# Will this change to a Trainium2 kernel pass its check?

The kernel runs 3 model parts in a row (bertb, ebf, cerebras) on the 8 cores of one Trainium2 chip. It is written with Tile and Bass and kept as a source tree under src/, which a build step joins into one file. The check builds it, runs it in the instruction-level simulator with the race detector on, and compares the outputs with a reference. The source before the change passes.

## The change

~~~diff
--- a/src/bertb/ffn.py
+++ b/src/bertb/ffn.py
@@ -96,20 +96,18 @@
             if h == 23 or (h % 6 == 5 and i == ORDER[1]):
                 op.then_inc(s.pe, 1)
     return n._replace(pe=n.pe + 29, act=n.act + 24)
-def norm_m(k, n):
+def norm_m(k, n, i, pe):
     nc, s, t = k.nc, k.s, k.t
+    m = TILES[i][1]
+    col = lambda c: t["stat"][0:m, 16 * i + c : 16 * i + c + 1]
+    ps, tmp = pair(k, 4 + 2 * i, m), t["tmp"][0:m, i, :]
     nc.vector.wait_ge(s.first["bcast"], 32)
-    for o, i in enumerate(ORDER):
-        m = TILES[i][1]
-        dve, pool = n.dve + 5 * o, n.pool + 2 * o
-        col = lambda c: t["stat"][0:m, 16 * i + c : 16 * i + c + 1]
-        ps, tmp = pair(k, 4 + 2 * i, m), t["tmp"][0:m, i, :]
-        nc.vector.wait_ge(s.pe, n.pe - 1 + o)
-        norm.stats(nc, s, dve, pool, ps, t["stat"], m, 16 * i, EPS, t["par"], shift=False)
-        nc.vector.wait_ge(s.dve, dve + 3)
-        nc.vector.scalar_tensor_tensor(halves(tmp), ps, col(norm.MEAN), halves(t["gm_bm"][0:m, 0, :]), ALU.subtract, ALU.mult).then_inc(s.dve, 1)
-        nc.vector.wait_ge(s.dve, dve + 4)
-        nc.vector.wait_ge(s.pool, pool + 2)
-        nc.vector.scalar_tensor_tensor(t["y0"][0:m, i, :], tmp, col(norm.RSTD), t["gm_bm"][0:m, 1, :], ALU.mult, ALU.add).then_inc(s.dve, 1)
-    return n._replace(dve=n.dve + 10, pool=n.pool + 4)
+    nc.vector.wait_ge(s.pe, pe)
+    norm.stats(nc, s, n.dve, n.pool, ps, t["stat"], m, 16 * i, EPS, t["par"], shift=False)
+    nc.vector.wait_ge(s.dve, n.dve + 3)
+    nc.vector.scalar_tensor_tensor(halves(tmp), ps, col(norm.MEAN), halves(t["gm_bm"][0:m, 0, :]), ALU.subtract, ALU.mult).then_inc(s.dve, 1)
+    nc.vector.wait_ge(s.dve, n.dve + 4)
+    nc.vector.wait_ge(s.pool, n.pool + 2)
+    nc.vector.scalar_tensor_tensor(t["y0"][0:m, i, :], tmp, col(norm.RSTD), t["gm_bm"][0:m, 1, :], ALU.mult, ALU.add).then_inc(s.dve, 1)
+    return n._replace(dve=n.dve + 5, pool=n.pool + 2)
 
--- a/src/ebf/attend.py
+++ b/src/ebf/attend.py
@@ -2,6 +2,7 @@
 from src.common import stream
 from src.common.mm import accumulate
 from src.common.types import ACT, ALU, AX
+from src.ebf import conv
 from src.ebf.config import HEAD, HEADS, LOC
 def rows_of(tensor, head):
     return tensor[64 * (head % 2) : 64 * (head % 2) + 64]
@@ -37,47 +38,69 @@
     ).then_inc(att["ex"], 1)
 def turn(k, n, h):
     nc, att, t = k.nc, k.s.att, k.t
+    copied = "rc" if h % 2 else "mx"
     nc.tensor.wait_ge(att["ex"], ATT["ex"] + h + 1)
     if h >= 2:
-        nc.tensor.wait_ge(att["mx"], ATT["mx"] + h - 1)
+        nc.tensor.wait_ge(att[copied], ATT[copied] + h // 2)
     for g in range(6):
         op = nc.tensor.transpose(k.arena.bank16(4 + h % 2, 128, 128, 128 * g), t["prob"][:, h % 2, 128 * g : 128 * g + 128], t["ident"][:])
     op.then_inc(att["st"], 1)
-    nc.vector.wait_ge(att["st"], ATT["st"] + h + 1)
+def copy(k, n, h):
+    engine = k.nc.scalar if h % 2 else k.nc.vector
+    att, t = k.s.att, k.t
+    engine.wait_ge(att["st"], ATT["st"] + h + 1)
     if h >= 2:
-        nc.vector.wait_ge(att["av"], ATT["av"] + h - 1)
-    nc.vector.tensor_copy(t["probT"][:, h % 2].rearrange("p g q -> p (g q)"), k.arena.bank16(4 + h % 2, 128, 768)).then_inc(att["mx"], 1)
+        engine.wait_ge(att["av"], ATT["av"] + h - 1)
+    dst, src = t["probT"][:, h % 2].rearrange("p g q -> p (g q)"), k.arena.bank16(4 + h % 2, 128, 768)
+    if h % 2:
+        k.nc.scalar.copy(dst, src).then_inc(att["rc"], 1)
+    else:
+        k.nc.vector.tensor_copy(dst, src).then_inc(att["mx"], 1)
 def product(k, n, h):
     nc, s, att, t = k.nc, k.s, k.s.att, k.t
     if h in (0, 6):
         nc.tensor.wait_ge(s.rx[f"val{h // 6}"], 16)
-    nc.tensor.wait_ge(att["mx"], ATT["mx"] + h + 1)
+    copied = "rc" if h % 2 else "mx"
+    nc.tensor.wait_ge(att[copied], ATT[copied] + h // 2 + 1)
     ps = k.arena.bank(6, 128, HEAD, HEAD * h)
     accumulate(nc, ps, [(t["probT"][:, h % 2, g, :], t["value_all"][:, g, HEAD * h : HEAD * h + HEAD]) for g in range(6)]).then_inc(att["av"], 1)
 def emit(k, n):
     nc, s, att, t = k.nc, k.s, k.s.att, k.t
-    nc.tensor.wait_ge(s.dve, n.dve)
     nc.tensor.wait_ge(s.act, n.act)
     nc.vector.memset(t["prob"][96:128], 0.0).then_inc(s.dve, 1)
     nc.scalar.wait_ge(s.dve, n.dve + 1)
+    nc.tensor.wait_ge(s.dve, n.dve + 1)
     score(k, n, 0)
     score(k, n, 1)
     exponential(k, n, 0)
     for h in range(HEADS):
         if h + 1 < HEADS:
             exponential(k, n, h + 1)
-        turn(k, n, h)
         if h + 2 < HEADS:
             score(k, n, h + 2)
+        if h == 1:
+            conv.taps(k, n.pe, n.dve + 1, 0, 7)
+        elif h == 3:
+            conv.taps(k, n.pe + 2, n.dve + 2, 1, 7)
+        elif h == 5:
+            conv.taps(k, n.pe + 3, n.dve + 3, 2, 7)
+        elif h == 7:
+            conv.project(k, n.pe + 4, n.dve + 4, 0, 7)
+        turn(k, n, h)
+        copy(k, n, h)
+        if h == 8:
+            nc.tensor.wait_ge(s.dve, n.dve + 7)
         if h:
             product(k, n, h - 1)
     product(k, n, HEADS - 1)
     sums = t["max_sum"][:, 12:24]
     nc.vector.wait_ge(att["ex"], ATT["ex"] + HEADS)
     nc.vector.reciprocal(sums, sums).then_inc(s.dve, 1)
-    nc.vector.wait_ge(s.dve, n.dve + 2)
+    nc.vector.wait_ge(s.dve, n.dve + 8)
     nc.vector.wait_ge(att["av"], ATT["av"] + HEADS)
     mix = k.arena.bank(6, LOC, 768).rearrange("p (h e) -> p h e", h=HEADS)
-    nc.vector.tensor_tensor(t["mixn"][0:LOC, :].rearrange("p (h e) -> p h e", h=HEADS), mix, sums.unsqueeze(2).broadcast_to([LOC, HEADS, HEAD]), ALU.mult).then_inc(s.dve, 1)
-    return n._replace(pe=n.pe + 2, dve=n.dve + 3)
+    each = sums.unsqueeze(2).broadcast_to([LOC, HEADS, HEAD])
+    nc.vector.tensor_tensor(t["mixn"][0:LOC, :].rearrange("p (h e) -> p h e", h=HEADS), mix, each, ALU.mult).then_inc(s.dve, 1)
+    conv.project(k, n.pe + 6, n.dve + 9, 1, 5)
+    return n._replace(pe=n.pe + 7, dve=n.dve + 12)
 
--- a/src/ebf/conv.py
+++ b/src/ebf/conv.py
@@ -1,46 +1,31 @@
 from src.common import stream
 from src.common.mm import accumulate, cols
-from src.common.types import ACT, ALU
+from src.common.types import ALU
 from src.common.vec import column
 from src.ebf.config import MID, NEAR, TAPS
-def taps(k, n):
+def taps(k, pe, dve, g, bank):
     nc, s, t = k.nc, k.s, k.t
-    nc.tensor.wait_ge(s.dve, n.dve)
-    nc.tensor.wait_ge(s.pool, n.pool)
-    nc.vector.wait_ge(s.act, n.act)
-    for g in range(3):
-        if g == 2:
-            nc.tensor.wait_ge(s.dve, n.dve + 1)
-        for c in range(4 * g, 4 * g + 4):
-            u = t["uT"][:, c, :].rearrange("p (g q) -> p g q", g=3)
-            ps = k.arena.bank(6 + g % 2, 128, MID, MID * (c % 4))
-            op = accumulate(nc, ps, [(t["dg7"][:, c, j, :], u[:, :, j : j + NEAR]) for j in range(TAPS)])
-        op.then_inc(s.pe, 1)
-        nc.vector.wait_ge(s.pe, n.pe + g + 1)
-        chunks = slice(4 * g, 4 * g + 4)
-        a = t["aT"][:, chunks, :].rearrange("p c (g q) -> p c g q", g=3)[:, :, :, 3:37]
-        conv = k.arena.bank(6 + g % 2, 128, 4 * MID).rearrange("p (c g q) -> p c g q", c=4, g=3)
-        nc.vector.tensor_tensor(t["gated"][:, chunks, :].rearrange("p c (g q) -> p c g q", g=3), a, conv, ALU.mult).then_inc(s.dve, 1)
-    return n._replace(pe=n.pe + 3, dve=n.dve + 3)
-def project(k, n):
+    nc.tensor.wait_ge(s.dve, dve)
+    for c in range(4 * g, 4 * g + 4):
+        u = t["uT"][:, c, :].rearrange("p (g q) -> p g q", g=3)
+        op = accumulate(nc, k.arena.bank(bank, 128, MID, MID * (c % 4)), [(t["dg7"][:, c, j, :], u[:, :, j : j + NEAR]) for j in range(TAPS)])
+    op.then_inc(s.pe, 1)
+    nc.vector.wait_ge(s.pe, pe + 1)
+    chunks = slice(4 * g, 4 * g + 4)
+    a = t["aT"][:, chunks, :].rearrange("p c (g q) -> p c g q", g=3)[:, :, :, 3:37]
+    conv = k.arena.bank(bank, 128, 4 * MID).rearrange("p (c g q) -> p c g q", c=4, g=3)
+    nc.vector.tensor_tensor(t["gated"][:, chunks, :].rearrange("p c (g q) -> p c g q", g=3), a, conv, ALU.mult).then_inc(s.dve, 1)
+def project(k, pe, dve, g, bank):
     nc, s, t = k.nc, k.s, k.t
     bias = cols(t["vec"], column("ebf_b_out"), 6)
+    nc.tensor.wait_ge(s.dve, dve)
     for b in range(2):
         stream.arrived(nc.tensor, s, k.u[f"ebf_out{b}"])
-    nc.tensor.wait_ge(s.dve, n.dve)
-    nc.tensor.wait_ge(s.act, n.act)
-    for m in range(6):
-        if m >= 4:
-            nc.tensor.wait_ge(s.act if m % 2 else s.dve, (n.act if m % 2 else n.dve) + m // 2 - 1)
-        ps = k.arena.bank(m % 4, 128, MID)
+    for m in range(3 * g, 3 * g + 3):
         w = lambda c: k.u[f"ebf_out{c // 6}"].tensor[:, c % 6, 128 * m : 128 * m + 128]
-        accumulate(nc, ps, [(w(c), t["gated"][:, c, :]) for c in range(12)]).then_inc(s.pe, 1)
-        dst = t["pairT"][:, 6 + m, :]
-        if m % 2:
-            nc.scalar.wait_ge(s.pe, n.pe + m + 1)
-            nc.scalar.activation(out=dst, in_=ps, func=ACT.Identity, bias=bias[m]).then_inc(s.act, 1)
-        else:
-            nc.vector.wait_ge(s.pe, n.pe + m + 1)
-            nc.vector.tensor_scalar(dst, ps, bias[m], None, ALU.add).then_inc(s.dve, 1)
-    return n._replace(pe=n.pe + 6, dve=n.dve + 3, act=n.act + 3)
+        op = accumulate(nc, k.arena.bank(bank, 128, MID, MID * (m % 3)), [(w(c), t["gated"][:, c, :]) for c in range(12)])
+    op.then_inc(s.pe, 1)
+    nc.vector.wait_ge(s.pe, pe + 1)
+    for m in range(3 * g, 3 * g + 3):
+        nc.vector.tensor_scalar(t["pairT"][:, 6 + m, :], k.arena.bank(bank, 128, MID, MID * (m % 3)), bias[m], None, ALU.add).then_inc(s.dve, 1)
 
--- a/src/ebf/gate.py
+++ b/src/ebf/gate.py
@@ -4,7 +4,7 @@
 from src.common.vec import column
 from src.ebf.config import CH, EPS, LOC
 ORDER = tuple(range(12, 24)) + tuple(range(12))
-SUM_AT = 18
+SUM_AT, VAR_AT = 13, 20
 def up(k, n):
     nc, s, t = k.nc, k.s, k.t
     bias = cols(t["vec"], column("ebf_b_in"), 24)
@@ -12,6 +12,8 @@
         if i == SUM_AT:
             sum_channels(k, n)
             center(k, n)
+        if i == VAR_AT:
+            variance(k, n)
         w = k.u[f"ebf_in{h // 6}"]
         if h % 6 == 0:
             stream.arrived(nc.tensor, s, w)
@@ -22,11 +24,12 @@
             nc.tensor.wait_ge(s.act, n.act)
         ps = k.arena.bank(i % 4, 128, LOC)
         accumulate(nc, ps, [(w.tensor[:, c, 128 * (h % 6) : 128 * (h % 6) + 128], t["hgT"][:, c, :]) for c in range(6)]).then_inc(s.pe, 1)
-        nc.scalar.wait_ge(s.pe, n.pe + i + 1 + (i >= SUM_AT))
+        nc.scalar.wait_ge(s.pe, n.pe + i + 1 + (i >= SUM_AT) + (i >= VAR_AT))
         dst = t["uT"][:, h - 12, :] if h >= 12 else t["aT"][:, h, :]
         nc.scalar.activation(out=dst, in_=ps, func=ACT.Gelu_apprx_tanh, bias=bias[h]).then_inc(s.act, 1)
-    scale(k, n)
-    return n._replace(pe=n.pe + 27, act=n.act + 24, dve=n.dve + 20, pool=n.pool + 1)
+    nc.tensor.wait_ge(s.dve, n.dve + 5)
+    accumulate(nc, k.arena.bank(4, 128, LOC), [(t["ones_f"][0:LOC, :], t["diag_g"][:])]).then_inc(s.pe, 1)
+    return n._replace(pe=n.pe + 27, act=n.act + 24, dve=n.dve + 5, pool=n.pool + 1)
 def sum_channels(k, n):
     k.nc.tensor.wait_ge(k.s.act, n.act + 12)
     ones = k.t["ones"][:, 0:128]
@@ -41,27 +44,31 @@
     nc.vector.tensor_tensor(t["cT"][:], t["uT"][:], everywhere(t["mean_g"][:]), ALU.subtract).then_inc(s.dve, 1)
     nc.vector.wait_ge(s.dve, n.dve + 2)
     nc.vector.tensor_tensor(t["sq"][:], t["cT"][:], t["cT"][:], ALU.mult).then_inc(s.dve, 1)
-def scale(k, n):
+def variance(k, n):
     nc, s, t = k.nc, k.s, k.t
     nc.tensor.wait_ge(s.dve, n.dve + 3)
     var = k.arena.bank(5, LOC, 1)
     accumulate(nc, var, [(t["sq"][:, c, :], t["ones"][:, 0:1]) for c in range(12)]).then_inc(s.pe, 1)
-    nc.vector.wait_ge(s.pe, n.pe + 26)
+    nc.vector.wait_ge(s.pe, n.pe + VAR_AT + 2)
     nc.vector.tensor_scalar(t["var_g"][:, 0:1], var, 1.0 / CH, EPS, ALU.mult, ALU.add).then_inc(s.dve, 1)
     nc.gpsimd.wait_ge(s.dve, n.dve + 4)
     nc.gpsimd.tensor_tensor(t["var_g"][:, 1:2], t["var_g"][:, 0:1], t["par"][0:LOC, 4:5], ALU.pow).then_inc(s.pool, 1)
     nc.vector.wait_ge(s.pool, n.pool + 1)
     nc.vector.tensor_scalar(t["diag_g"][:], t["ident"][0:LOC, 0:LOC], t["var_g"][:, 1:2], None, ALU.mult).then_inc(s.dve, 1)
-    nc.tensor.wait_ge(s.dve, n.dve + 5)
-    rstd = k.arena.bank(4, 128, LOC)
-    accumulate(nc, rstd, [(t["ones_f"][0:LOC, :], t["diag_g"][:])]).then_inc(s.pe, 1)
-    nc.vector.wait_ge(s.pe, n.pe + 27)
-    nc.vector.tensor_tensor(t["cT"][:], t["cT"][:], everywhere(rstd), ALU.mult).then_inc(s.dve, 1)
+def scale(k, n):
+    nc, s, t = k.nc, k.s, k.t
+    nc.vector.wait_ge(s.pe, n.pe)
+    nc.vector.tensor_tensor(t["cT"][:], t["cT"][:], everywhere(k.arena.bank(4, 128, LOC)), ALU.mult).then_inc(s.dve, 1)
     gain, bias = cols(t["vec"], column("ebf_g_s"), 12), cols(t["vec"], column("ebf_b_s"), 12)
-    nc.vector.wait_ge(s.dve, n.dve + 6)
-    for c in range(12):
+    nc.vector.wait_ge(s.dve, n.dve + 1)
+    nc.scalar.wait_ge(s.dve, n.dve + 1)
+    for c in range(7):
         nc.vector.tensor_scalar(t["uT"][:, c, :], t["cT"][:, c, :], gain[c], bias[c], ALU.mult, ALU.add).then_inc(s.dve, 1)
-    nc.vector.wait_ge(s.dve, n.dve + 18)
+    for c in range(7, 12):
+        nc.scalar.activation(out=t["uT"][:, c, :], in_=t["cT"][:, c, :], func=ACT.Identity, bias=bias[c], scale=gain[c]).then_inc(s.act, 1)
+    nc.vector.wait_ge(s.dve, n.dve + 8)
+    nc.vector.wait_ge(s.act, n.act + 5)
     for side, edge in ((2, slice(0, 4)), (3, slice(LOC - 4, LOC))):
         nc.vector.tensor_scalar(t["uT"][:, :, edge], t["uT"][:, :, edge], t["par"][:, side : side + 1], None, ALU.mult).then_inc(s.dve, 1)
+    return n._replace(dve=n.dve + 10, act=n.act + 5)
 
--- a/src/ebf/merge.py
+++ b/src/ebf/merge.py
@@ -8,7 +8,7 @@
     nc, s, t = k.nc, k.s, k.t
     w = k.u["ebf_o"]
     bias = cols(t["vec"], column("ebf_b_o"), 6)
-    nc.tensor.wait_ge(s.dve, n.dve)
+    nc.tensor.wait_ge(s.dve, n.dve - 3)
     for c in range(6):
         op = nc.tensor.transpose(k.arena.bank16(c // 3, 128, LOC, LOC * (c % 3)), t["mixn"][0:LOC, 128 * c : 128 * c + 128], t["ident"][0:LOC, 0:LOC])
         if c % 3 == 2:
--- a/src/ebf/norm_in.py
+++ b/src/ebf/norm_in.py
@@ -5,10 +5,10 @@
 def emit(k, n):
     nc, s, t = k.nc, k.s, k.t
     x = t["y0"][0:LOC, 1, :]
-    nc.vector.wait_ge(s.dve, n.dve - 5)
-    norm.stats(nc, s, n.dve, n.pool, halves(x), t["stat"], LOC, 0, EPS, t["par"])
+    nc.vector.wait_ge(s.dve, n.dve)
+    norm.stats(nc, s, n.dve, n.pool, halves(x), t["stat"], LOC, 16, EPS, t["par"])
     nc.scalar.wait_ge(s.pool, n.pool + 3)
-    norm.normalize(nc, s, t["xhat"][:], x, t["stat"], LOC, 0)
+    norm.normalize(nc, s, t["xhat"][:], x, t["stat"], LOC, 16)
     nc.tensor.wait_ge(s.act, n.act + 1)
     transpose.to_psum(nc, s, k.arena, t["xhat"], t["ident"], LOC, (0, 1))
     nc.vector.wait_ge(s.pe, n.pe + 1)
--- a/src/ebf/plan.py
+++ b/src/ebf/plan.py
@@ -7,12 +7,10 @@
 PE_NORM = before.PE_END
 PE_KEYS = PE_NORM + 2
 PE_VALUES = PE_KEYS + 6
-PE_QUERIES = PE_VALUES + 2
-PE_GATE = PE_QUERIES + 6
-PE_CONV = PE_GATE + 27
-PE_GATE_OUT = PE_CONV + 3
-PE_ATTEND = PE_GATE_OUT + 6
-PE_PROJECT = PE_ATTEND + 2
+PE_GATE = PE_VALUES + 2
+PE_QUERIES = PE_GATE + 27
+PE_ATTEND = PE_QUERIES + 6
+PE_PROJECT = PE_ATTEND + 7
 PE_MERGE = PE_PROJECT + 8
 PE_NORM_M = PE_MERGE + 4
 PE_UP = PE_NORM_M + 2
@@ -50,15 +48,15 @@
             ("key_own", [128, 6, OWN], BF16, 58496),
             ("value_own", [OWN, D], BF16, 59648),
             ("qT", [128, 6, LOC], BF16, 61184),
-            ("x2", [OWN, D], BF16, 62720),
-            ("xhat2", [OWN, D], BF16, 64256),
-            ("h2T", [128, 6, OWN], BF16, 65792),
-            ("hid1T", [128, 12, OWN], BF16, 66944),
+            ("x2", [OWN, D], BF16, 65792),
+            ("xhat2", [OWN, D], BF16, 67328),
+            ("h2T", [128, 6, OWN], BF16, 68864),
+            ("hid1T", [128, 12, OWN], BF16, 70016),
             ("y1", [OWN, D], BF16, 61184),
-            ("hand_all", [128, 8, 6, 32], BF16, 69248),
+            ("hand_all", [128, 8, 6, 32], BF16, 62720),
             ("max_sum", [LOC, 24], F32, 27232),
             ("sel", [LOC, OWN], BF16, 27040),
-            ("ha_own", [128, 6, OWN], BF16, 66944),
+            ("ha_own", [128, 6, OWN], BF16, 68864),
             ("xhat3", [32, D], BF16, 54080),
             ("hand_own", [128, 6, 32], BF16, 58496),
         ],
@@ -68,17 +66,17 @@
     rows = lambda name, r0, r1: ins[f"ebf_w_{name}"][r0:r1, :].rearrange("(k p) n -> p k n", p=128)
     out = [
         Unit("ebf_k", [128, 6, D], by_chunks(w("k", 0, D), 3), PE_VALUES),
-        Unit("ebf_v", [128, 6, D], by_chunks(w("v", 0, D), 3), PE_QUERIES),
-        Unit("ebf_q", [128, 6, D], by_chunks(w("q", 0, D), 3), PE_GATE),
+        Unit("ebf_v", [128, 6, D], by_chunks(w("v", 0, D), 3), PE_GATE),
     ]
-    for b, done in ((2, 6), (3, 12), (0, 18), (1, 25)):
+    for b, done in ((2, 6), (3, 12), (0, 19), (1, 26)):
         out.append(Unit(f"ebf_in{b}", [128, 6, D], by_chunks(w("in", D * b, D * b + D), 3), PE_GATE + done))
-    for b in range(2):
-        out.append(Unit(f"ebf_out{b}", [128, 6, D], by_chunks(rows("out", D * b, D * b + D), 3), PE_ATTEND))
+    out.append(Unit("ebf_q", [128, 6, D], by_chunks(w("q", 0, D), 3), PE_ATTEND))
     for b in range(2):
         window = lambda q: bass.AP(pbpad, pid * -32 + (736 - 256 * (2 - q) + 6 * b * PB), [[1, 40], [PB, 6], [1, D]])
         parts = [(slice(40 * q, 40 * q + 40), window(q)) for q in range(3)]
-        out.append(Unit(f"ebf_bias{b}", [LOC, 6, D], parts[0:2], PE_ATTEND + b + 1, parts[2]))
+        out.append(Unit(f"ebf_bias{b}", [LOC, 6, D], parts[0:2], PE_ATTEND + 2 + 4 * b, parts[2]))
+    for b in range(2):
+        out.append(Unit(f"ebf_out{b}", [128, 6, D], by_chunks(rows("out", D * b, D * b + D), 3), PE_PROJECT))
     out.append(Unit("ebf_o", [128, 6, D], by_chunks(w("o", 0, D), 3), PE_MERGE))
     for b in range(2):
         out.append(Unit(f"ebf_merge{b}", [128, 6, D], by_chunks(rows("merge", D * b, D * b + D), 3), PE_NORM_M))
--- a/src/ebf/project.py
+++ b/src/ebf/project.py
@@ -32,14 +32,14 @@
     nc.vector.tensor_copy(t["ha_own"][:].rearrange("p c (g q) -> p c g q", g=3), t["haT"][:].rearrange("p c (g q) -> p c g q", g=3)[:, :, :, 4:36]).then_inc(s.dve, 1)
     nc.tensor.wait_ge(s.dve, n.dve + 1)
     for b in range(2):
-        ps = pair(k.arena, 4, OWN)[:, b]
+        ps = pair(k.arena, 6, OWN)[:, b]
         part = slice(384 * b, 384 * b + 384)
         accumulate(nc, ps, [(t["ones"][0:1, 0:OWN], t["rows1"][0:1, B_V + 384 * b : B_V + 384 * b + 384])], stop=False)
         accumulate(nc, ps, [(t["ha_own"][:, c, :], w.tensor[:, c, part]) for c in range(6)], start=False).then_inc(s.pe, 1)
     nc.vector.wait_ge(s.pe, n.pe + 1)
-    nc.vector.tensor_copy(t["value_own"][:, 0:384], pair(k.arena, 4, OWN)[:, 0]).then_inc(s.dve, 1)
+    nc.vector.tensor_copy(t["value_own"][:, 0:384], pair(k.arena, 6, OWN)[:, 0]).then_inc(s.dve, 1)
     nc.scalar.wait_ge(s.pe, n.pe + 2)
-    nc.scalar.copy(t["value_own"][:, 384:], pair(k.arena, 4, OWN)[:, 1]).then_inc(s.act, 1)
+    nc.scalar.copy(t["value_own"][:, 384:], pair(k.arena, 6, OWN)[:, 1]).then_inc(s.act, 1)
     return n._replace(pe=n.pe + 2, dve=n.dve + 2, act=n.act + 1)
 def send(k, n):
     nc, s, t = k.nc, k.s, k.t
@@ -62,10 +62,10 @@
     bias = cols(t["vec"], column("ebf_b_q"), 6)
     for m in range(6):
         if m >= 2:
-            nc.tensor.wait_ge(s.dve, n.dve + m - 1)
+            nc.tensor.wait_ge(s.act, n.act + m - 1)
         ps = k.arena.bank(6 + m % 2, 128, LOC)
         accumulate(nc, ps, [(w.tensor[:, c, 128 * m : 128 * m + 128], t["haT"][:, c, :]) for c in range(6)]).then_inc(s.pe, 1)
-        nc.vector.wait_ge(s.pe, n.pe + m + 1)
-        nc.vector.tensor_scalar(t["qT"][:, m, :], ps, bias[m], 0.125, ALU.add, ALU.mult).then_inc(s.dve, 1)
-    return n._replace(pe=n.pe + 6, dve=n.dve + 6)
+        nc.scalar.wait_ge(s.pe, n.pe + m + 1)
+        nc.scalar.activation(out=t["qT"][:, m, :], in_=ps, func=ACT.Identity, bias=bias[m], scale=0.125).then_inc(s.act, 1)
+    return n._replace(pe=n.pe + 6, act=n.act + 6)
 
--- a/src/ebf/taps.py
+++ b/src/ebf/taps.py
@@ -4,8 +4,10 @@
 def gate(k, n):
     k.nc.gpsimd.wait_ge(k.s.dve, n.dve)
     k.nc.gpsimd.wait_ge(k.s.pool, n.pool)
+    b_q = k.t["vec"][:, column("ebf_b_q") : column("ebf_b_q") + 6]
+    k.nc.gpsimd.tensor_scalar(b_q, b_q, 0.125, None, ALU.mult).then_inc(k.s.pool, 1)
     diagonals(k, "dg7", column("ebf_taps"), 7)
-    return n._replace(pool=n.pool + 12)
+    return n._replace(pool=n.pool + 13)
 def merge(k, n):
     mid = k.t["vec"][:, column("ebf_merge_taps") + 12 : column("ebf_merge_taps") + 24]
     k.nc.gpsimd.tensor_scalar(mid, mid, 1.0, None, ALU.add).then_inc(k.s.pool, 1)
--- a/src/schedule.py
+++ b/src/schedule.py
@@ -13,7 +13,7 @@
 from src.common.kernel import Kernel
 from src.common.types import BF16, Counts
 from src.ebf import attend as ebf_attend
-from src.ebf import conv, gate, hand, merge, mlp, norm_in, taps
+from src.ebf import gate, hand, merge, mlp, norm_in, taps
 from src.ebf import load as ebf_load
 from src.ebf import output as ebf_output
 from src.ebf import plan as ebf_plan
@@ -63,28 +63,27 @@
     n = ffn.project(k, n)
     nc.sync.wait_ge(s.pe, n.pe)
     ebf_load.rows(k)
-    stream.load(nc, s, [u for u in k.u.values() if bertb_plan.PE_OUT < u.after <= ebf_plan.PE_CONV])
+    stream.load(nc, s, [u for u in k.u.values() if bertb_plan.PE_OUT < u.after <= ebf_plan.PE_ATTEND])
     n = ffn.norm_a(k, n)
     before_up = n
     ffn.up(k, n)
     n = ffn.down(k, before_up)
-    n = ffn.norm_m(k, n)
-    n = taps.select(k, n)
-    return n
+    n = ffn.norm_m(k, n, 1, bertb_plan.PE_END - 1)
+    return taps.select(k, n)
 def ebf(k, n, pid):
     n = norm_in.emit(k, n)
     n = ebf_project.keys(k, n)
     n = ebf_project.values(k, n)
     ebf_project.send(k, n)
+    n = ffn.norm_m(k, n, 0, bertb_plan.PE_END)
     output.send(k, n)
+    n = gate.up(k, n)
+    n = gate.scale(k, n)
     n = ebf_project.queries(k, n)
-    n = gate.up(k, n)
-    n = conv.taps(k, n)
+    n = ebf_attend.emit(k, n)
     k.nc.sync.wait_ge(k.s.dve, n.dve)
     cer_load.rows(k, pid)
-    stream.load(k.nc, k.s, [u for u in k.u.values() if u.after > ebf_plan.PE_CONV])
-    n = conv.project(k, n)
-    n = ebf_attend.emit(k, n)
+    stream.load(k.nc, k.s, [u for u in k.u.values() if u.after > ebf_plan.PE_ATTEND])
     n = merge.project(k, n)
     n = merge.emit(k, n)
     n = mlp.norm_m(k, n)
~~~

## Review

The change reorders the EBF phase, moves tiles in src/ebf/plan.py and splits norm_m in src/bertb/ffn.py. In src/ebf/plan.py, which tiles lie at which offsets, and what units are loaded with what release counts?

~~~text
$ cat -n src/ebf/plan.py | sed -n '1,80p'
1	from concourse import bass
2	from src.bertb import plan as before
3	from src.common import arena as A
4	from src.common.stream import Unit, by_chunks
5	from src.common.types import BF16, F32
6	from src.ebf.config import D, LOC, MID, OWN
7	PE_NORM = before.PE_END
8	PE_KEYS = PE_NORM + 2
9	PE_VALUES = PE_KEYS + 6
10	PE_QUERIES = PE_VALUES + 2
11	PE_GATE = PE_QUERIES + 6
12	PE_CONV = PE_GATE + 27
13	PE_GATE_OUT = PE_CONV + 3
14	PE_ATTEND = PE_GATE_OUT + 6
15	PE_PROJECT = PE_ATTEND + 2
16	PE_MERGE = PE_PROJECT + 8
17	PE_NORM_M = PE_MERGE + 4
18	PE_UP = PE_NORM_M + 2
19	PE_DOWN = PE_UP + 12
20	PE_HAND = PE_DOWN + 1
21	PE_END = PE_HAND + 1
22	B_V, B_MERGE, B_DOWN = 0, 768, 1536
23	PB = 1552
24	def tensors(arena):
25	    diagonals = A.table(arena, A.DIAG, A.WORK, [("dg7", [128, 12, 7, 128], BF16, 0), ("dg3", [128, 12, 3, 128], BF16, 21504)])
26	    return diagonals | A.table(
27	        arena, A.WORK, A.END,
28	        [
29	            ("rows1", [1, 2304], BF16, 0),
30	            ("mixn", [128, D], BF16, 4608),
31	            ("mixT1", [128, 6, LOC], BF16, 6144),
32	            ("aT", [128, 12, LOC], BF16, 9632),
33	            ("uT", [128, 12, LOC], BF16, 12512),
34	            ("cT", [128, 12, LOC], BF16, 15392),
35	            ("sq", [128, 12, LOC], BF16, 18272),
36	            ("mean_g", [128, LOC], F32, 21152),
37	            ("var_g", [LOC, 2], F32, 21632),
38	            ("diag_g", [LOC, LOC], F32, 27840),
39	            ("gated", [128, 12, MID], BF16, 22112),
40	            ("pairT", [128, 12, MID], BF16, 24576),
41	            ("mT", [128, 12, OWN], BF16, 15392),
42	            ("ones_f", [128, 128], F32, 27328),
43	            ("prob", [128, 2, D], BF16, 29344),
44	            ("probT", [128, 2, 6, 128], BF16, 32416),
45	            ("key_all", [128, 8, 6, OWN], BF16, 35648),
46	            ("value_all", [128, 6, D], BF16, 44864),
47	            ("xhat", [LOC, D], BF16, 54080),
48	            ("haT", [128, 6, LOC], BF16, 55616),
49	            ("hgT", [128, 6, LOC], BF16, 57056),
50	            ("key_own", [128, 6, OWN], BF16, 58496),
51	            ("value_own", [OWN, D], BF16, 59648),
52	            ("qT", [128, 6, LOC], BF16, 61184),
53	            ("x2", [OWN, D], BF16, 62720),
54	            ("xhat2", [OWN, D], BF16, 64256),
55	            ("h2T", [128, 6, OWN], BF16, 65792),
56	            ("hid1T", [128, 12, OWN], BF16, 66944),
57	            ("y1", [OWN, D], BF16, 61184),
58	            ("hand_all", [128, 8, 6, 32], BF16, 69248),
59	            ("max_sum", [LOC, 24], F32, 27232),
60	            ("sel", [LOC, OWN], BF16, 27040),
61	            ("ha_own", [128, 6, OWN], BF16, 66944),
62	            ("xhat3", [32, D], BF16, 54080),
63	            ("hand_own", [128, 6, 32], BF16, 58496),
64	        ],
65	    )
66	def units(ins, pbpad, pid):
67	    w = lambda name, c0, c1: ins[f"ebf_w_{name}"][:, c0:c1].rearrange("(k p) n -> p k n", p=128)
68	    rows = lambda name, r0, r1: ins[f"ebf_w_{name}"][r0:r1, :].rearrange("(k p) n -> p k n", p=128)
69	    out = [
70	        Unit("ebf_k", [128, 6, D], by_chunks(w("k", 0, D), 3), PE_VALUES),
71	        Unit("ebf_v", [128, 6, D], by_chunks(w("v", 0, D), 3), PE_QUERIES),
72	        Unit("ebf_q", [128, 6, D], by_chunks(w("q", 0, D), 3), PE_GATE),
73	    ]
74	    for b, done in ((2, 6), (3, 12), (0, 18), (1, 25)):
75	        out.append(Unit(f"ebf_in{b}", [128, 6, D], by_chunks(w("in", D * b, D * b + D), 3), PE_GATE + done))
76	    for b in range(2):
77	        out.append(Unit(f"ebf_out{b}", [128, 6, D], by_chunks(rows("out", D * b, D * b + D), 3), PE_ATTEND))
78	    for b in range(2):
79	        window = lambda q: bass.AP(pbpad, pid * -32 + (736 - 256 * (2 - q) + 6 * b * PB), [[1, 40], [PB, 6], [1, D]])
80	        parts = [(slice(40 * q, 40 * q + 40), window(q)) for q in range(3)]
~~~

The table gives offsets and sizes in WORK: hand_all would move from 69248 to 62720, x2 to 65792, h2T and ha_own to 68864. Which order does src/schedule.py run the phases in, and where are loads issued?

~~~text
$ cat -n src/schedule.py | sed -n '1,80p'
1	from contextlib import ExitStack
2	from src.bertb import attend, ffn, load, output, project
3	from src.bertb import plan as bertb_plan
4	from src.cerebras import attend as cer_attend
5	from src.cerebras import load as cer_load
6	from src.cerebras import mlp as cer_mlp
7	from src.cerebras import out as cer_out
8	from src.cerebras import output as cer_output
9	from src.cerebras import plan as cer_plan
10	from src.cerebras import project as cer_project
11	from src.common import arena as A
12	from src.common import consts, exchange, sems, stream, vec
13	from src.common.kernel import Kernel
14	from src.common.types import BF16, Counts
15	from src.ebf import attend as ebf_attend
16	from src.ebf import conv, gate, hand, merge, mlp, norm_in, taps
17	from src.ebf import load as ebf_load
18	from src.ebf import output as ebf_output
19	from src.ebf import plan as ebf_plan
20	from src.ebf import project as ebf_project
21	def run(tc, ins, outs):
22	    nc = tc.nc
23	    with ExitStack() as stack:
24	        arena = A.Arena(nc, stack)
25	        t = consts.tensors(arena) | bertb_plan.tensors(arena) | ebf_plan.tensors(arena) | cer_plan.tensors(arena)
26	        shapes = {"y0": [1280, 768], "y1": [768, 768], "y2": [256, 1536], "y1_all": [256, 768], "xpad": [264, 768], "pbpad": [12, ebf_plan.PB]}
27	        dram = {name: nc.dram_tensor(f"{name}_rows", shape, BF16) for name, shape in shapes.items()}
28	        pid = nc.sync.partition_id()
29	        units = stream.place(arena, bertb_plan.units(ins) + ebf_plan.units(ins, dram["pbpad"], pid) + cer_plan.units(ins, pid))
30	        k = Kernel(nc, sems.alloc(tc), t, units, arena, ins, dram)
31	        done = {(k.s.done, i + 1): [dram[f"y{i}"][:]] for i in range(3)}
32	        done[k.s.done, 3] += [x[:] for x in (*t.values(), *(u.tensor for u in units.values()), arena.psum)]
33	        done[k.s.done, 3] += [dram[x][:] for x in ("y1_all", "xpad", "pbpad")]
34	        with tc.tile_critical(name="stack", done=done):
35	            n = bertb(k, pid)
36	            n = ebf(k, n, pid)
37	            cerebras(k, n, pid)
38	        store(tc, outs, dram)
39	def bertb(k, pid):
40	    nc, s, t = k.nc, k.s, k.t
41	    n = Counts()
42	    consts.load_id(nc, s, t)
43	    load.first_act(k)
44	    load.first_sync(k)
45	    n = consts.emit(nc, s, n, t)
46	    load.rows_sync(k)
47	    load.own_sync(k, pid)
48	    vec.load(nc, s, k.ins, t["vec_rows"])
49	    cer_load.columns(k, pid)
50	    ebf_load.position_bias(k)
51	    stream.load(nc, s, [u for u in k.u.values() if u.after <= bertb_plan.PE_OUT])
52	    n = project.frames(k, n)
53	    n = project.emit(k, n)
54	    n = project.half_of_b(k, n)
55	    n = vec.transpose(nc, s, n, k.arena, t["vec_rows"], t["ident"], t["vec"], 0)
56	    n = taps.gate(k, n)
57	    n = attend.emit(k, n)
58	    n = attend.windows_of_a(k, n)
59	    nc.gpsimd.wait_ge(s.att["mv"], len(attend.CHUNKS))
60	    nc.gpsimd.wait_ge(s.pool, n.pool)
61	    exchange.scatter(k, t["recv"][:], t["send"][:].rearrange("p r q -> p (r q)"), "mix0", "R p (S f) -> S p R f")
62	    n = taps.merge(k, n)
63	    n = ffn.project(k, n)
64	    nc.sync.wait_ge(s.pe, n.pe)
65	    ebf_load.rows(k)
66	    stream.load(nc, s, [u for u in k.u.values() if bertb_plan.PE_OUT < u.after <= ebf_plan.PE_CONV])
67	    n = ffn.norm_a(k, n)
68	    before_up = n
69	    ffn.up(k, n)
70	    n = ffn.down(k, before_up)
71	    n = ffn.norm_m(k, n)
72	    n = taps.select(k, n)
73	    return n
74	def ebf(k, n, pid):
75	    n = norm_in.emit(k, n)
76	    n = ebf_project.keys(k, n)
77	    n = ebf_project.values(k, n)
78	    ebf_project.send(k, n)
79	    output.send(k, n)
80	    n = ebf_project.queries(k, n)
~~~

Phases run in the order bertb, ebf, cerebras, and the sync queue issues unit loads split at PE_CONV before the change. Which units and counts does src/bertb/plan.py define, and where do y0 and tmp lie?

~~~text
$ cat -n src/bertb/plan.py | sed -n '1,80p'
1	from concourse import bass
2	from src.bertb.config import D, HALF, LOC, T
3	from src.common import arena as A
4	from src.common.stream import Unit, by_chunks
5	from src.common.types import BF16, F32
6	PAD = T + 8
7	def tensors(arena):
8	    first = [
9	        ("xs", [128, 10, D], BF16, 0),
10	        ("xT", [128, 6, PAD], BF16, 15360),
11	        ("wkqv", [128, 3, 6, 192], BF16, 30816),
12	        ("ka", [128, T], BF16, 42336),
13	        ("kb", [128, T], BF16, 44896),
14	        ("qa", [128, T], BF16, 47456),
15	        ("qbn", [64, PAD], BF16, 50016),
16	        ("qb", [128, 8 * HALF], BF16, 52608),
17	        ("vab", [128, 10, 2, 128], BF16, 54080),
18	        ("recv", [128, 8, LOC], BF16, 59200),
19	        ("rows0", [1, 2112], BF16, 62144),
20	        ("own", [120, 2, D], BF16, 67136),
21	        ("gm_bm", [120, 2, D], BF16, 70208),
22	        ("pm", [128, 8], F32, 73280),
23	        ("nm", [128, 16], BF16, 73312),
24	        ("y0", [120, 2, D], BF16, 73568),
25	    ]
26	    over_xs = [
27	        ("pt", [128, 4, 512], BF16, 0),
28	        ("mixa", [64, PAD], BF16, 4096),
29	        ("send", [128, 8, LOC], BF16, 6688),
30	        ("rinv", [64, 512], F32, 9632),
31	        ("kept", [64, 2, 480], F32, 11680),
32	    ]
33	    ffn = [
34	        ("zhat", [120, 2, D], BF16, 15360),
35	        ("x1T", [128, 6, LOC], BF16, 18432),
36	        ("hidT", [128, 24, LOC], BF16, 20640),
37	        ("tmp", [120, 2, D], F32, 29472),
38	    ]
39	    return A.table(arena, A.WORK, A.END, first + over_xs + ffn)
40	PE_PROJECT, PE_VEC, PE_ATTEND, PE_OUT, PE_NORM, PE_UP, PE_DOWN, PE_END = 0, 16, 19, 22, 24, 28, 52, 57
41	ATT = {"sc": 32, "mx": 32, "nm": 16, "rw": 16, "rc": 5, "st": 50, "ex": 50, "av": 50, "mv": 5}
42	B_KQV, B_O, B_DOWN = 0, 576, 1344
43	def units(ins):
44	    wo, up, down = ins["bertb_w_o"], ins["bertb_w_up"], ins["bertb_w_down"]
45	    lo, hi = slice(0, 64), slice(64, 128)
46	    out = []
47	    for h in range(2):
48	        a = bass.AP(wo, 128 * h * D, [[D, 64], [192 * D, 4], [1, D]])
49	        b = bass.AP(wo, 64 * D, [[D, 64], [192 * D, 4], [1, D]])
50	        out.append(Unit(f"bertb_wo{h}", [128, 4, D], [(lo, a), (hi, b)], PE_NORM))
51	    for b in range(4):
52	        src = up[:, 768 * b : 768 * b + 768].rearrange("(k p) n -> p k n", p=128)
53	        out.append(Unit(f"bertb_up{b}", [128, 6, 768], by_chunks(src, 3), PE_UP + 6 * b + 6))
54	    for b in range(4):
55	        src = down[768 * b : 768 * b + 768, :].rearrange("(k p) n -> p k n", p=128)
56	        out.append(Unit(f"bertb_down{b}", [128, 6, D], by_chunks(src, 3), PE_DOWN + b + 1 + b // 3))
57	    return out
~~~

The attention of src/ebf/attend.py is where the change inserts the convolution. What do its score, exponential and turn wait for before the change?

~~~text
$ cat -n src/ebf/attend.py | sed -n '1,80p'
1	from src.bertb.plan import ATT
2	from src.common import stream
3	from src.common.mm import accumulate
4	from src.common.types import ACT, ALU, AX
5	from src.ebf.config import HEAD, HEADS, LOC
6	def rows_of(tensor, head):
7	    return tensor[64 * (head % 2) : 64 * (head % 2) + 64]
8	def score(k, n, h):
9	    nc, s, att, t = k.nc, k.s, k.s.att, k.t
10	    bias = k.u[f"ebf_bias{h // 6}"]
11	    if h % 6 == 0:
12	        stream.arrived(nc.tensor, s, bias)
13	    if h >= 2:
14	        nc.tensor.wait_ge(att["ex"], ATT["ex"] + h - 1)
15	    ps = k.arena.bank(2 * (h % 2), LOC, 768)
16	    for g in range(3):
17	        window = bias.tensor[:, h % 6, 256 * g : 256 * g + 256].rearrange("p (r a i) -> p a r i", r=8, a=2)
18	        op = accumulate(nc, ps[:, 256 * g : 256 * g + 256], [(t["flip"][0:LOC, :], window)], start=g != 1, stop=False)
19	    if h % 6 == 5:
20	        op.then_inc(s.pe, 1)
21	    if h in (0, 6):
22	        nc.tensor.wait_ge(s.rx[f"key{h // 6}"], 16)
23	    for g in range(3):
24	        keys = rows_of(t["key_all"], h)[:, :, h // 2, 32 * g : 32 * g + 32].rearrange("p r (a i) -> p a r i", a=2)
25	        op = accumulate(nc, ps[:, 256 * g : 256 * g + 256], [(rows_of(t["qT"], h)[:, h // 2, :], keys)], start=False, stop=g != 0)
26	    op.then_inc(att["sc"], 1)
27	    nc.vector.wait_ge(att["sc"], ATT["sc"] + h + 1)
28	    nc.vector.tensor_reduce(t["max_sum"][:, h : h + 1], ps, AX.X, ALU.max, negate=True).then_inc(att["nm"], 1)
29	def exponential(k, n, h):
30	    nc, att, t = k.nc, k.s.att, k.t
31	    nc.scalar.wait_ge(att["nm"], ATT["nm"] + h + 1)
32	    if h >= 2:
33	        nc.scalar.wait_ge(att["st"], ATT["st"] + h - 1)
34	    nc.scalar.activation(
35	        out=t["prob"][0:LOC, h % 2, :], in_=k.arena.bank(2 * (h % 2), LOC, 768), func=ACT.Exp, bias=t["max_sum"][:, h : h + 1],
36	        accum_out=t["max_sum"][:, 12 + h : 13 + h],
37	    ).then_inc(att["ex"], 1)
38	def turn(k, n, h):
39	    nc, att, t = k.nc, k.s.att, k.t
40	    nc.tensor.wait_ge(att["ex"], ATT["ex"] + h + 1)
41	    if h >= 2:
42	        nc.tensor.wait_ge(att["mx"], ATT["mx"] + h - 1)
43	    for g in range(6):
44	        op = nc.tensor.transpose(k.arena.bank16(4 + h % 2, 128, 128, 128 * g), t["prob"][:, h % 2, 128 * g : 128 * g + 128], t["ident"][:])
45	    op.then_inc(att["st"], 1)
46	    nc.vector.wait_ge(att["st"], ATT["st"] + h + 1)
47	    if h >= 2:
48	        nc.vector.wait_ge(att["av"], ATT["av"] + h - 1)
49	    nc.vector.tensor_copy(t["probT"][:, h % 2].rearrange("p g q -> p (g q)"), k.arena.bank16(4 + h % 2, 128, 768)).then_inc(att["mx"], 1)
50	def product(k, n, h):
51	    nc, s, att, t = k.nc, k.s, k.s.att, k.t
52	    if h in (0, 6):
53	        nc.tensor.wait_ge(s.rx[f"val{h // 6}"], 16)
54	    nc.tensor.wait_ge(att["mx"], ATT["mx"] + h + 1)
55	    ps = k.arena.bank(6, 128, HEAD, HEAD * h)
56	    accumulate(nc, ps, [(t["probT"][:, h % 2, g, :], t["value_all"][:, g, HEAD * h : HEAD * h + HEAD]) for g in range(6)]).then_inc(att["av"], 1)
57	def emit(k, n):
58	    nc, s, att, t = k.nc, k.s, k.s.att, k.t
59	    nc.tensor.wait_ge(s.dve, n.dve)
60	    nc.tensor.wait_ge(s.act, n.act)
61	    nc.vector.memset(t["prob"][96:128], 0.0).then_inc(s.dve, 1)
62	    nc.scalar.wait_ge(s.dve, n.dve + 1)
63	    score(k, n, 0)
64	    score(k, n, 1)
65	    exponential(k, n, 0)
66	    for h in range(HEADS):
67	        if h + 1 < HEADS:
68	            exponential(k, n, h + 1)
69	        turn(k, n, h)
70	        if h + 2 < HEADS:
71	            score(k, n, h + 2)
72	        if h:
73	            product(k, n, h - 1)
74	    product(k, n, HEADS - 1)
75	    sums = t["max_sum"][:, 12:24]
76	    nc.vector.wait_ge(att["ex"], ATT["ex"] + HEADS)
77	    nc.vector.reciprocal(sums, sums).then_inc(s.dve, 1)
78	    nc.vector.wait_ge(s.dve, n.dve + 2)
79	    nc.vector.wait_ge(att["av"], ATT["av"] + HEADS)
80	    mix = k.arena.bank(6, LOC, 768).rearrange("p (h e) -> p h e", h=HEADS)
~~~

The gate is one of the reordered parts. What does src/ebf/gate.py count, wait for and write before the change?

~~~text
$ cat -n src/ebf/gate.py | sed -n '1,70p'
1	from src.common import stream
2	from src.common.mm import accumulate, cols
3	from src.common.types import ACT, ALU
4	from src.common.vec import column
5	from src.ebf.config import CH, EPS, LOC
6	ORDER = tuple(range(12, 24)) + tuple(range(12))
7	SUM_AT = 18
8	def up(k, n):
9	    nc, s, t = k.nc, k.s, k.t
10	    bias = cols(t["vec"], column("ebf_b_in"), 24)
11	    for i, h in enumerate(ORDER):
12	        if i == SUM_AT:
13	            sum_channels(k, n)
14	            center(k, n)
15	        w = k.u[f"ebf_in{h // 6}"]
16	        if h % 6 == 0:
17	            stream.arrived(nc.tensor, s, w)
18	        if i >= 4:
19	            nc.tensor.wait_ge(s.act, n.act + i - 3)
20	        else:
21	            nc.tensor.wait_ge(s.dve, n.dve)
22	            nc.tensor.wait_ge(s.act, n.act)
23	        ps = k.arena.bank(i % 4, 128, LOC)
24	        accumulate(nc, ps, [(w.tensor[:, c, 128 * (h % 6) : 128 * (h % 6) + 128], t["hgT"][:, c, :]) for c in range(6)]).then_inc(s.pe, 1)
25	        nc.scalar.wait_ge(s.pe, n.pe + i + 1 + (i >= SUM_AT))
26	        dst = t["uT"][:, h - 12, :] if h >= 12 else t["aT"][:, h, :]
27	        nc.scalar.activation(out=dst, in_=ps, func=ACT.Gelu_apprx_tanh, bias=bias[h]).then_inc(s.act, 1)
28	    scale(k, n)
29	    return n._replace(pe=n.pe + 27, act=n.act + 24, dve=n.dve + 20, pool=n.pool + 1)
30	def sum_channels(k, n):
31	    k.nc.tensor.wait_ge(k.s.act, n.act + 12)
32	    ones = k.t["ones"][:, 0:128]
33	    accumulate(k.nc, k.arena.bank(4, 128, LOC), [(ones, k.t["uT"][:, c, :]) for c in range(12)]).then_inc(k.s.pe, 1)
34	def everywhere(stat):
35	    return stat.unsqueeze(1).broadcast_to([128, 12, LOC])
36	def center(k, n):
37	    nc, s, t = k.nc, k.s, k.t
38	    nc.vector.wait_ge(s.pe, n.pe + SUM_AT + 1)
39	    nc.vector.tensor_scalar(t["mean_g"][:], k.arena.bank(4, 128, LOC), 1.0 / CH, None, ALU.mult).then_inc(s.dve, 1)
40	    nc.vector.wait_ge(s.dve, n.dve + 1)
41	    nc.vector.tensor_tensor(t["cT"][:], t["uT"][:], everywhere(t["mean_g"][:]), ALU.subtract).then_inc(s.dve, 1)
42	    nc.vector.wait_ge(s.dve, n.dve + 2)
43	    nc.vector.tensor_tensor(t["sq"][:], t["cT"][:], t["cT"][:], ALU.mult).then_inc(s.dve, 1)
44	def scale(k, n):
45	    nc, s, t = k.nc, k.s, k.t
46	    nc.tensor.wait_ge(s.dve, n.dve + 3)
47	    var = k.arena.bank(5, LOC, 1)
48	    accumulate(nc, var, [(t["sq"][:, c, :], t["ones"][:, 0:1]) for c in range(12)]).then_inc(s.pe, 1)
49	    nc.vector.wait_ge(s.pe, n.pe + 26)
50	    nc.vector.tensor_scalar(t["var_g"][:, 0:1], var, 1.0 / CH, EPS, ALU.mult, ALU.add).then_inc(s.dve, 1)
51	    nc.gpsimd.wait_ge(s.dve, n.dve + 4)
52	    nc.gpsimd.tensor_tensor(t["var_g"][:, 1:2], t["var_g"][:, 0:1], t["par"][0:LOC, 4:5], ALU.pow).then_inc(s.pool, 1)
53	    nc.vector.wait_ge(s.pool, n.pool + 1)
54	    nc.vector.tensor_scalar(t["diag_g"][:], t["ident"][0:LOC, 0:LOC], t["var_g"][:, 1:2], None, ALU.mult).then_inc(s.dve, 1)
55	    nc.tensor.wait_ge(s.dve, n.dve + 5)
56	    rstd = k.arena.bank(4, 128, LOC)
57	    accumulate(nc, rstd, [(t["ones_f"][0:LOC, :], t["diag_g"][:])]).then_inc(s.pe, 1)
58	    nc.vector.wait_ge(s.pe, n.pe + 27)
59	    nc.vector.tensor_tensor(t["cT"][:], t["cT"][:], everywhere(rstd), ALU.mult).then_inc(s.dve, 1)
60	    gain, bias = cols(t["vec"], column("ebf_g_s"), 12), cols(t["vec"], column("ebf_b_s"), 12)
61	    nc.vector.wait_ge(s.dve, n.dve + 6)
62	    for c in range(12):
63	        nc.vector.tensor_scalar(t["uT"][:, c, :], t["cT"][:, c, :], gain[c], bias[c], ALU.mult, ALU.add).then_inc(s.dve, 1)
64	    nc.vector.wait_ge(s.dve, n.dve + 18)
65	    for side, edge in ((2, slice(0, 4)), (3, slice(LOC - 4, LOC))):
66	        nc.vector.tensor_scalar(t["uT"][:, :, edge], t["uT"][:, :, edge], t["par"][:, side : side + 1], None, ALU.mult).then_inc(s.dve, 1)
~~~

The values projection moves to banks 6 and 7 and the queries to the Activation engine. What does src/ebf/project.py wait for and count around these?

~~~text
$ cat -n src/ebf/project.py | sed -n '1,72p'
1	from src.common import exchange, stream
2	from src.common.mm import accumulate, cols, pair
3	from src.common.types import ACT, ALU
4	from src.common.vec import column
5	from src.ebf.config import D, LOC, OWN, own
6	from src.ebf.plan import B_V
7	def keys(k, n):
8	    nc, s, t = k.nc, k.s, k.t
9	    w = k.u["ebf_k"]
10	    stream.arrived(nc.tensor, s, w)
11	    nc.tensor.wait_ge(s.dve, n.dve - 3)
12	    nc.tensor.wait_ge(s.act, n.act - 3)
13	    bias = cols(t["vec"], column("ebf_b_k"), 6)
14	    for m in range(6):
15	        if m >= 2:
16	            nc.tensor.wait_ge(s.act if m % 2 else s.dve, (n.act if m % 2 else n.dve) + m // 2)
17	        ps = k.arena.bank(2 + m % 2, 128, LOC)
18	        accumulate(nc, ps, [(w.tensor[:, c, 128 * m : 128 * m + 128], t["haT"][:, c, :]) for c in range(6)]).then_inc(s.pe, 1)
19	        dst = t["key_own"][:, m, :].rearrange("p (g q) -> p g q", g=3)
20	        if m % 2:
21	            nc.scalar.wait_ge(s.pe, n.pe + m + 1)
22	            nc.scalar.activation(out=dst, in_=own(ps), func=ACT.Identity, bias=bias[m]).then_inc(s.act, 1)
23	        else:
24	            nc.vector.wait_ge(s.pe, n.pe + m + 1)
25	            nc.vector.tensor_scalar(dst, own(ps), bias[m], None, ALU.add).then_inc(s.dve, 1)
26	    return n._replace(pe=n.pe + 6, dve=n.dve + 3, act=n.act + 3)
27	def values(k, n):
28	    nc, s, t = k.nc, k.s, k.t
29	    w = k.u["ebf_v"]
30	    stream.arrived(nc.tensor, s, w)
31	    nc.tensor.wait_ge(s.first["row1"], 48)
32	    nc.vector.tensor_copy(t["ha_own"][:].rearrange("p c (g q) -> p c g q", g=3), t["haT"][:].rearrange("p c (g q) -> p c g q", g=3)[:, :, :, 4:36]).then_inc(s.dve, 1)
33	    nc.tensor.wait_ge(s.dve, n.dve + 1)
34	    for b in range(2):
35	        ps = pair(k.arena, 4, OWN)[:, b]
36	        part = slice(384 * b, 384 * b + 384)
37	        accumulate(nc, ps, [(t["ones"][0:1, 0:OWN], t["rows1"][0:1, B_V + 384 * b : B_V + 384 * b + 384])], stop=False)
38	        accumulate(nc, ps, [(t["ha_own"][:, c, :], w.tensor[:, c, part]) for c in range(6)], start=False).then_inc(s.pe, 1)
39	    nc.vector.wait_ge(s.pe, n.pe + 1)
40	    nc.vector.tensor_copy(t["value_own"][:, 0:384], pair(k.arena, 4, OWN)[:, 0]).then_inc(s.dve, 1)
41	    nc.scalar.wait_ge(s.pe, n.pe + 2)
42	    nc.scalar.copy(t["value_own"][:, 384:], pair(k.arena, 4, OWN)[:, 1]).then_inc(s.act, 1)
43	    return n._replace(pe=n.pe + 2, dve=n.dve + 2, act=n.act + 1)
44	def send(k, n):
45	    nc, s, t = k.nc, k.s, k.t
46	    nc.gpsimd.wait_ge(s.tx, 16)
47	    for i in range(2):
48	        nc.gpsimd.wait_ge(s.dve, n.dve - 3 + i)
49	        nc.gpsimd.wait_ge(s.act, n.act - 3 + 2 * i)
50	        part = slice(3 * i, 3 * i + 3)
51	        to, mine = t["key_all"][:, :, part].rearrange("p r m q -> p r (m q)"), t["key_own"][:, part].rearrange("p m q -> p (m q)")
52	        exchange.gather(k, to, mine, f"key{i}", "R p f -> S p R f")
53	    nc.gpsimd.wait_ge(s.dve, n.dve)
54	    nc.gpsimd.wait_ge(s.act, n.act)
55	    for i in range(2):
56	        part = slice(384 * i, 384 * i + 384)
57	        exchange.gather(k, t["value_all"][:, :, part], t["value_own"][:, part], f"val{i}", "R (g i) f -> S (R i) g f", g=6)
58	def queries(k, n):
59	    nc, s, t = k.nc, k.s, k.t
60	    w = k.u["ebf_q"]
61	    stream.arrived(nc.tensor, s, w)
62	    bias = cols(t["vec"], column("ebf_b_q"), 6)
63	    for m in range(6):
64	        if m >= 2:
65	            nc.tensor.wait_ge(s.dve, n.dve + m - 1)
66	        ps = k.arena.bank(6 + m % 2, 128, LOC)
67	        accumulate(nc, ps, [(w.tensor[:, c, 128 * m : 128 * m + 128], t["haT"][:, c, :]) for c in range(6)]).then_inc(s.pe, 1)
68	        nc.vector.wait_ge(s.pe, n.pe + m + 1)
69	        nc.vector.tensor_scalar(t["qT"][:, m, :], ps, bias[m], 0.125, ALU.add, ALU.mult).then_inc(s.dve, 1)
70	    return n._replace(pe=n.pe + 6, dve=n.dve + 6)
~~~

The printed gate, attention and projection lines show n-based counts, and attend uses the att counters mx and, after the change, rc. Hazards: (a) att mx or rc bases in later attention; (b) hand_all bytes against BERT-B tiles under remote writes; (c) bank 5 in merge; (d) pool and dve offsets in output and norm. For (a): how often and from which engine is rc incremented in src/bertb/attend.py, and does a later wait follow it?

~~~text
$ cat -n src/bertb/attend.py | sed -n '44,112p'
44	def row_copy(k, c):
45	    head, q0, nq = CHUNKS[c]
46	    k.nc.scalar.wait_ge(k.s.att["rw"], unit0(c + 1))
47	    k.nc.scalar.copy(k.t[f"q{head}"][64:65, q0 : q0 + nq], k.arena.bank(mix_bank(c), 1, nq, row0=64)).then_inc(k.s.att["rc"], 1)
48	def turned(k, c, i):
49	    nc, att = k.nc, k.s.att
50	    head, q0, nq = CHUNKS[c]
51	    e = N_KEY * c + i
52	    if i == 0:
53	        nc.tensor.wait_ge(att["rc"], c + 1)
54	    if e >= 2:
55	        nc.tensor.wait_ge(att["ex"], e - 1)
56	    nc.tensor.matmul(
57	        k.arena.bank(4 + e % 2, 128, nq), k.t[f"k{head}"][:, 128 * i : 128 * i + 128], k.t[f"q{head}"][:, q0 : q0 + nq], start=True, stop=True
58	    ).then_inc(att["st"], 1)
59	def exponential(k, c, i):
60	    nc, att = k.nc, k.s.att
61	    nq, e = CHUNKS[c][2], N_KEY * c + i
62	    nc.scalar.wait_ge(att["st"], e + 1)
63	    if e >= RING:
64	        nc.scalar.wait_ge(att["av"], e - RING + 1)
65	    nc.scalar.activation(out=k.t["pt"][:, e % RING, 0:nq], in_=k.arena.bank(4 + e % 2, 128, nq), func=ACT.Exp).then_inc(att["ex"], 1)
66	def product(k, c, i):
67	    nc, att = k.nc, k.s.att
68	    head, _, nq = CHUNKS[c]
69	    e = N_KEY * c + i
70	    nc.tensor.wait_ge(att["ex"], e + 1)
71	    nc.tensor.matmul(
72	        k.arena.bank(mix_bank(c), 128, nq), k.t["vab"][:, i, "ab".index(head), :], k.t["pt"][:, e % RING, 0:nq], start=i == 0, stop=i == N_KEY - 1
73	    ).then_inc(att["av"], 1)
74	def inverse(k, n, c):
75	    nc, s, att, t = k.nc, k.s, k.s.att, k.t
76	    nq = CHUNKS[c][2]
77	    nc.scalar.wait_ge(att["av"], N_KEY * (c + 1))
78	    if c:
79	        nc.scalar.wait_ge(att["mv"], c)
80	    nc.scalar.activation(out=t["rinv"][:, 0:nq], in_=k.arena.bank(mix_bank(c), 64, nq, row0=64), func=ACT.Ln).then_inc(s.act, 1)
81	    nc.scalar.wait_ge(s.act, n.act + 2 * c + 1)
82	    nc.scalar.activation(out=t["rinv"][:, 0:nq], in_=t["rinv"][:, 0:nq], func=ACT.Exp, scale=-1.0).then_inc(s.act, 1)
83	def mix(k, n, c):
84	    nc, s, att, t = k.nc, k.s, k.s.att, k.t
85	    head, q0, nq = CHUNKS[c]
86	    num, rinv = k.arena.bank(mix_bank(c), 64, nq), t["rinv"][:, 0:nq]
87	    nc.vector.wait_ge(s.act, n.act + 2 * c + 2)
88	    if head == "a":
89	        nc.vector.tensor_tensor(t["mixa"][:, q0 : q0 + nq], num, rinv, ALU.mult).then_inc(att["mv"], 1)
90	        return
91	    dve = n.dve + 2 * (c - 3)
92	    for half in range(2):
93	        nc.vector.tensor_scalar(t["kept"][:, half, 0:nq], rinv, t["par"][0:64, 1 - half : 2 - half], None, ALU.mult).then_inc(s.dve, 1)
94	    for half in range(2):
95	        nc.vector.wait_ge(s.dve, dve + 1 + half)
96	        out = t["send"][64:128]
97	        if q0 == 0:
98	            out, by = out[:, :, 32 * half : 32 * half + 32], lambda ap: ap.rearrange("p (r q) -> p r q", r=8)
99	        else:
100	            out = out[:, :, 64:].rearrange("p r (g q) -> p g r q", g=3)[:, :, :, 20 * half : 20 * half + 20]
101	            by = lambda ap: ap.rearrange("p (g r q) -> p g r q", g=3, r=8)
102	        op = nc.vector.tensor_tensor(out, by(num), by(t["kept"][:, half, 0:nq]), ALU.mult)
103	    op.then_inc(att["mv"], 1)
104	def ahead(c, i):
105	    u = len(units(c))
106	    if i < 8:
107	        return [(score, c, j // 2, j % 2) for j in range(2 * u) if 8 * j // (2 * u) == i]
108	    return [(turn, c, j) for j in range(u) if (j == u - 1) == (i == 9)]
109	def run(k, item):
110	    item[0](k, *item[1:])
111	    if item[0] is score and item[3] == 1:
112	        negate(k, *item[1:3])
~~~

Five rc increments come from row_copy on the Activation queue, one per chunk, so base 5 fits copy on odd heads. Where do the PE increments of down in src/bertb/ffn.py stand, which tiles does down read late, and what does the old norm_m show for the waits?

~~~text
$ cat -n src/bertb/ffn.py | sed -n '75,116p'
75	def down(k, n):
76	    nc, s, t = k.nc, k.s, k.t
77	    for i in ORDER:
78	        first, m = TILES[i]
79	        for b in range(2):
80	            ps = pair(k, 4 + 2 * i, m)[:, b]
81	            nc.tensor.matmul(ps, t["ones"][0:1, 0:m], t["rows0"][0:1, B_DOWN + 384 * b : B_DOWN + 384 * b + 384], start=True, stop=False)
82	            for c in range(3):
83	                x1 = t["x1T"][:, 3 * b + c, first : first + m]
84	                nc.tensor.matmul(ps[:, 128 * c : 128 * c + 128], x1, t["ident"][:], start=False, stop=False)
85	    for h in range(24):
86	        w = k.u[f"bertb_down{h // 6}"]
87	        if h % 6 == 0:
88	            stream.arrived(nc.tensor, s, w)
89	        nc.tensor.wait_ge(s.act, n.act + h + 1)
90	        for i in ORDER:
91	            first, m = TILES[i]
92	            for b in range(2):
93	                op = nc.tensor.matmul(
94	                    pair(k, 4 + 2 * i, m)[:, b], t["hidT"][:, h, first : first + m], w.tensor[:, h % 6, 384 * b : 384 * b + 384], start=False, stop=h == 23
95	                )
96	            if h == 23 or (h % 6 == 5 and i == ORDER[1]):
97	                op.then_inc(s.pe, 1)
98	    return n._replace(pe=n.pe + 29, act=n.act + 24)
99	def norm_m(k, n):
100	    nc, s, t = k.nc, k.s, k.t
101	    nc.vector.wait_ge(s.first["bcast"], 32)
102	    for o, i in enumerate(ORDER):
103	        m = TILES[i][1]
104	        dve, pool = n.dve + 5 * o, n.pool + 2 * o
105	        col = lambda c: t["stat"][0:m, 16 * i + c : 16 * i + c + 1]
106	        ps, tmp = pair(k, 4 + 2 * i, m), t["tmp"][0:m, i, :]
107	        nc.vector.wait_ge(s.pe, n.pe - 1 + o)
108	        norm.stats(nc, s, dve, pool, ps, t["stat"], m, 16 * i, EPS, t["par"], shift=False)
109	        nc.vector.wait_ge(s.dve, dve + 3)
110	        nc.vector.scalar_tensor_tensor(halves(tmp), ps, col(norm.MEAN), halves(t["gm_bm"][0:m, 0, :]), ALU.subtract, ALU.mult).then_inc(s.dve, 1)
111	        nc.vector.wait_ge(s.dve, dve + 4)
112	        nc.vector.wait_ge(s.pool, pool + 2)
113	        nc.vector.scalar_tensor_tensor(t["y0"][0:m, i, :], tmp, col(norm.RSTD), t["gm_bm"][0:m, 1, :], ALU.mult, ALU.add).then_inc(s.dve, 1)
114	    return n._replace(dve=n.dve + 10, pool=n.pool + 4)
~~~

The last increments of down are one per tile, so PE_END minus 1 and PE_END fit the new norm_m waits. How many dve and pool steps does norm.stats in src/common/norm.py make with and without shift, and do they wait absolutely?

~~~text
$ cat -n src/common/norm.py | sed -n '1,50p'
1	from src.common.types import ACT, ALU
2	MEAN, VAR, RSTD, SHIFT = 12, 13, 14, 15
3	REGION = 16
4	def stats(nc, s, dve, pool, x, stat, m, base, eps, par, shift=True):
5	    st = stat[0:m, base : base + 12].rearrange("p (a b) -> p a b", a=2)
6	    for i in range(2):
7	        nc.vector.bn_stats(out=st[:, i, :], in_=x[:, i, :]).then_inc(s.dve, 1)
8	    nc.vector.wait_ge(s.dve, dve + 2)
9	    nc.vector.bn_aggr(out=stat[0:m, base + MEAN : base + VAR + 1], in_=st).then_inc(s.dve, 1)
10	    rstd(nc, s, dve + 3, pool, stat, m, base, eps, par)
11	    if shift:
12	        col = lambda c: stat[0:m, base + c : base + c + 1]
13	        nc.gpsimd.wait_ge(s.pool, pool + 2)
14	        nc.gpsimd.tensor_scalar(col(SHIFT), col(MEAN), col(RSTD), -1.0, ALU.mult, ALU.mult).then_inc(s.pool, 1)
15	def rstd(nc, s, dve, pool, stat, m, base, eps, par):
16	    col = lambda c: stat[0:m, base + c : base + c + 1]
17	    nc.gpsimd.wait_ge(s.dve, dve)
18	    nc.gpsimd.tensor_scalar(col(VAR), col(VAR), eps, None, ALU.add).then_inc(s.pool, 1)
19	    nc.gpsimd.wait_ge(s.pool, pool + 1)
20	    nc.gpsimd.tensor_tensor(col(RSTD), col(VAR), par[0:m, 4:5], ALU.pow).then_inc(s.pool, 1)
21	def normalize(nc, s, out, x, stat, m, base):
22	    col = lambda c: stat[0:m, base + c : base + c + 1]
23	    nc.scalar.activation(out=out, in_=x, func=ACT.Identity, bias=col(SHIFT), scale=col(RSTD)).then_inc(s.act, 1)
~~~

norm.stats makes three dve steps and two pool steps, plus one pool step with shift, so the five and two of the new norm_m fit. What does src/bertb/output.py wait for before it sends y0, and does it use an n offset that the split norm_m would shift?

~~~text
$ cat -n src/bertb/output.py | sed -n '1,40p'
1	from src.common import exchange
2	SENDS = 4
3	def send(k, n):
4	    k.nc.gpsimd.wait_ge(k.s.dve, n.dve)
5	    y0, out = k.t["y0"], k.dram["y0"]
6	    for rank, to_rank0 in exchange.arms(k):
7	        to_rank0(out[64 * rank : 64 * rank + 64, :], y0[0:64, 0, :], "out0")
8	        for g in range(3):
9	            row = 512 + 256 * g + 32 * rank
10	            to_rank0(out[row : row + 32, :], y0[40 * g + 4 : 40 * g + 36, 1, :], "out0")
~~~

output.py line 4 waits for n.dve, which the new order takes after tile 0. Hazard (c): which banks and waits does src/ebf/merge.py use right after attend, while DVE still drains bank 5?

~~~text
$ cat -n src/ebf/merge.py | sed -n '1,64p'
1	from src.common import stream
2	from src.common.mm import accumulate, cols, pair
3	from src.common.types import ACT, ALU
4	from src.common.vec import column
5	from src.ebf.config import LOC, MID, OWN, near
6	from src.ebf.plan import B_MERGE
7	def project(k, n):
8	    nc, s, t = k.nc, k.s, k.t
9	    w = k.u["ebf_o"]
10	    bias = cols(t["vec"], column("ebf_b_o"), 6)
11	    nc.tensor.wait_ge(s.dve, n.dve)
12	    for c in range(6):
13	        op = nc.tensor.transpose(k.arena.bank16(c // 3, 128, LOC, LOC * (c % 3)), t["mixn"][0:LOC, 128 * c : 128 * c + 128], t["ident"][0:LOC, 0:LOC])
14	        if c % 3 == 2:
15	            op.then_inc(s.pe, 1)
16	    flat = lambda b: t["mixT1"][:, 3 * b : 3 * b + 3, :].rearrange("p c q -> p (c q)")
17	    nc.vector.wait_ge(s.pe, n.pe + 1)
18	    nc.vector.tensor_copy(flat(0), k.arena.bank16(0, 128, 3 * LOC)).then_inc(s.dve, 1)
19	    nc.scalar.wait_ge(s.pe, n.pe + 2)
20	    nc.scalar.copy(flat(1), k.arena.bank16(1, 128, 3 * LOC)).then_inc(s.act, 1)
21	    stream.arrived(nc.tensor, s, w)
22	    nc.tensor.wait_ge(s.dve, n.dve + 1)
23	    nc.tensor.wait_ge(s.act, n.act + 1)
24	    for m in range(6):
25	        if m >= 4:
26	            nc.tensor.wait_ge(s.act if m % 2 else s.dve, (n.act if m % 2 else n.dve) + m // 2)
27	        ps = k.arena.bank(2 + m % 4, 128, MID)
28	        accumulate(nc, ps, [(w.tensor[:, c, 128 * m : 128 * m + 128], near(t["mixT1"][:, c, :])) for c in range(6)]).then_inc(s.pe, 1)
29	        dst = t["pairT"][:, m, :]
30	        if m % 2:
31	            nc.scalar.wait_ge(s.pe, n.pe + 2 + m + 1)
32	            nc.scalar.activation(out=dst, in_=ps, func=ACT.Identity, bias=bias[m]).then_inc(s.act, 1)
33	        else:
34	            nc.vector.wait_ge(s.pe, n.pe + 2 + m + 1)
35	            nc.vector.tensor_scalar(dst, ps, bias[m], None, ALU.add).then_inc(s.dve, 1)
36	    nc.vector.wait_ge(s.dve, n.dve + 4)
37	    nc.vector.wait_ge(s.act, n.act + 4)
38	    for side, edge in ((2, slice(0, 1)), (3, slice(MID - 1, MID))):
39	        nc.vector.tensor_scalar(t["pairT"][:, :, edge], t["pairT"][:, :, edge], t["par"][:, side : side + 1], None, ALU.mult).then_inc(s.dve, 1)
40	    return n._replace(pe=n.pe + 8, dve=n.dve + 6, act=n.act + 4)
41	def emit(k, n):
42	    nc, s, t = k.nc, k.s, k.t
43	    nc.tensor.wait_ge(s.dve, n.dve)
44	    nc.tensor.wait_ge(s.act, n.act)
45	    for b in range(2):
46	        ps = pair(k.arena, 4, OWN)[:, b]
47	        part = slice(384 * b, 384 * b + 384)
48	        accumulate(nc, ps, [(t["sel"][:], t["y0"][0:LOC, 1, part])], stop=False)
49	        accumulate(nc, ps, [(t["ones"][0:1, 0:OWN], t["rows1"][0:1, B_MERGE + 384 * b : B_MERGE + 384 * b + 384])], start=False, stop=False)
50	    for g in range(3):
51	        for c in range(4 * g, 4 * g + 4):
52	            x = t["pairT"][:, c, :].rearrange("p (g q) -> p g q", g=3)
53	            op = accumulate(nc, k.arena.bank(g, 128, OWN, OWN * (c % 4)), [(t["dg3"][:, c, j, :], x[:, :, j : j + 32]) for j in range(3)])
54	        op.then_inc(s.pe, 1)
55	        out = t["mT"][:, 4 * g : 4 * g + 4, :].rearrange("p c q -> p (c q)")
56	        if g % 2:
57	            nc.scalar.wait_ge(s.pe, n.pe + g + 1)
58	            nc.scalar.copy(out, k.arena.bank(g, 128, 4 * OWN)).then_inc(s.act, 1)
59	        else:
60	            nc.vector.wait_ge(s.pe, n.pe + g + 1)
61	            nc.vector.tensor_copy(out, k.arena.bank(g, 128, 4 * OWN)).then_inc(s.dve, 1)
62	    for i in range(2):
63	        stream.arrived(nc.tensor, s, k.u[f"ebf_merge{i}"])
64	    for c in range(12):
~~~

merge waits for n.dve+1 before bank 5. Hence (c) is ordered. In src/ebf/hand.py, what precedes the gather into hand_all, so that a fast core cannot write the bytes at 62720 while a slow core still reads rows0?

~~~text
$ cat -n src/ebf/hand.py | sed -n '1,30p'
1	from src.common import exchange, norm
2	from src.common.mm import halves
3	from src.ebf.config import EPS
4	def emit(k, n):
5	    nc, s, t = k.nc, k.s, k.t
6	    m, x = 32, t["y1"][0:32, :]
7	    nc.gpsimd.wait_ge(s.tx, 80)
8	    nc.gpsimd.wait_ge(s.dve, n.dve)
9	    nc.gpsimd.wait_ge(s.act, n.act)
10	    exchange.gather(k, k.dram["y1_all"][:, :], x, "seg2", "R p f -> S (R p) f")
11	    nc.vector.wait_ge(s.dve, n.dve)
12	    nc.vector.wait_ge(s.act, n.act)
13	    norm.stats(nc, s, n.dve, n.pool, halves(x), t["stat"], m, 0, EPS, t["par"])
14	    nc.scalar.wait_ge(s.pool, n.pool + 3)
15	    norm.normalize(nc, s, t["xhat3"][:], x, t["stat"], m, 0)
16	    nc.tensor.wait_ge(s.act, n.act + 1)
17	    for c in range(6):
18	        op = nc.tensor.transpose(k.arena.bank16(0, 128, m, m * c), t["xhat3"][:, 128 * c : 128 * c + 128], t["ident"][0:m, 0:m])
19	    op.then_inc(s.pe, 1)
20	    nc.vector.wait_ge(s.pe, n.pe + 1)
21	    nc.vector.tensor_copy(t["hand_own"][:].rearrange("p c q -> p (c q)"), k.arena.bank16(0, 128, 6 * m)).then_inc(s.dve, 1)
22	    nc.gpsimd.wait_ge(s.dve, n.dve + 4)
23	    exchange.gather(k, t["hand_all"][:].rearrange("p r c q -> p r (c q)"), t["hand_own"][:].rearrange("p c q -> p (c q)"), "hand", "R p f -> S p R f")
24	    return n._replace(dve=n.dve + 4, pool=n.pool + 3, act=n.act + 1, pe=n.pe + 1)
~~~

hand.py waits for tx 80 before its gathers. None of the hazards (a) to (d) was found to fire. Does the check agree that the changed kernel passes?

## Verdict

1. The change defers norm_m of tile 0, moves the queries after the gate, puts the convolution inside attention and moves tiles.
2. Tile 0: banks 4 and 5 stay untouched because values uses 6 and 7, and gate.up waits for n.dve; norm.stats gives three dve and two pool steps and norm_m adds two dve steps, five and two in all; output.py line 4 waits for n.dve.
3. hand_all at 62720 to 65792 meets rows0 (62144 to 66368); the last printed reader is ffn.down line 81, ahead of keys and values on PE, and a remote hand needs this core's values first.
4. Attention counts: PE goes taps0 +1, score 5 +2, taps1 +3, taps2 +4, project0 +5, score 11 +6, project1 +7, which matches the unit releases; DVE reaches +7 before bank 7 takes product 8, then +8, +9 and +12.
5. The rc base 5 fits the five row_copy increments, and the waits of turn and product on rc and mx use h // 2. Copies and exponentials wait for earlier steps of their own head and, from head 2 on, for earlier heads; no cycle appears.
6. In merge the wait for n.dve + 1 covers bank 5 before its reuse, and n.dve - 3 covers mixn.
7. Removed pool and act waits are covered through variance and scale.
8. The heaviest risk is a wrong count or a cycle in attention; worked through, it comes out clean.

Forecast: passes.

## The check

~~~text
tile_stack_bertb_ebf_cerebras.py: 41 modules, 1874 lines
Relative error of output 0 in the simulator: 3.541e-03
Relative error of output 1 in the simulator: 5.658e-03
Relative error of output 2 in the simulator: 6.309e-03
1 passed
~~~

## What the pass rests on

The check passes, with all three outputs near 4e-03 to 6e-03 relative error. The choice weighed is the dve wait in taps that guards bank 7. Does the changed src/ebf/conv.py hold that wait ahead of the accumulate loop, and is any other wait beside it?

~~~text
$ cat -n src/ebf/conv.py | sed -n '1,32p'
1	from src.common import stream
2	from src.common.mm import accumulate, cols
3	from src.common.types import ALU
4	from src.common.vec import column
5	from src.ebf.config import MID, NEAR, TAPS
6	def taps(k, pe, dve, g, bank):
7	    nc, s, t = k.nc, k.s, k.t
8	    nc.tensor.wait_ge(s.dve, dve)
9	    for c in range(4 * g, 4 * g + 4):
10	        u = t["uT"][:, c, :].rearrange("p (g q) -> p g q", g=3)
11	        op = accumulate(nc, k.arena.bank(bank, 128, MID, MID * (c % 4)), [(t["dg7"][:, c, j, :], u[:, :, j : j + NEAR]) for j in range(TAPS)])
12	    op.then_inc(s.pe, 1)
13	    nc.vector.wait_ge(s.pe, pe + 1)
14	    chunks = slice(4 * g, 4 * g + 4)
15	    a = t["aT"][:, chunks, :].rearrange("p c (g q) -> p c g q", g=3)[:, :, :, 3:37]
16	    conv = k.arena.bank(bank, 128, 4 * MID).rearrange("p (c g q) -> p c g q", c=4, g=3)
17	    nc.vector.tensor_tensor(t["gated"][:, chunks, :].rearrange("p c (g q) -> p c g q", g=3), a, conv, ALU.mult).then_inc(s.dve, 1)
18	def project(k, pe, dve, g, bank):
19	    nc, s, t = k.nc, k.s, k.t
20	    bias = cols(t["vec"], column("ebf_b_out"), 6)
21	    nc.tensor.wait_ge(s.dve, dve)
22	    for b in range(2):
23	        stream.arrived(nc.tensor, s, k.u[f"ebf_out{b}"])
24	    for m in range(3 * g, 3 * g + 3):
25	        w = lambda c: k.u[f"ebf_out{c // 6}"].tensor[:, c % 6, 128 * m : 128 * m + 128]
26	        op = accumulate(nc, k.arena.bank(bank, 128, MID, MID * (m % 3)), [(w(c), t["gated"][:, c, :]) for c in range(12)])
27	    op.then_inc(s.pe, 1)
28	    nc.vector.wait_ge(s.pe, pe + 1)
29	    for m in range(3 * g, 3 * g + 3):
30	        nc.vector.tensor_scalar(t["pairT"][:, 6 + m, :], k.arena.bank(bank, 128, MID, MID * (m % 3)), bias[m], None, ALU.add).then_inc(s.dve, 1)
~~~

In the changed src/ebf/attend.py, which PE waits stand between taps of group 0 at head 1 and taps of group 1 at head 3, and could they already imply that DVE has read bank 7?

~~~text
$ cat -n src/ebf/attend.py | sed -n '8,87p'
8	    return tensor[64 * (head % 2) : 64 * (head % 2) + 64]
9	def score(k, n, h):
10	    nc, s, att, t = k.nc, k.s, k.s.att, k.t
11	    bias = k.u[f"ebf_bias{h // 6}"]
12	    if h % 6 == 0:
13	        stream.arrived(nc.tensor, s, bias)
14	    if h >= 2:
15	        nc.tensor.wait_ge(att["ex"], ATT["ex"] + h - 1)
16	    ps = k.arena.bank(2 * (h % 2), LOC, 768)
17	    for g in range(3):
18	        window = bias.tensor[:, h % 6, 256 * g : 256 * g + 256].rearrange("p (r a i) -> p a r i", r=8, a=2)
19	        op = accumulate(nc, ps[:, 256 * g : 256 * g + 256], [(t["flip"][0:LOC, :], window)], start=g != 1, stop=False)
20	    if h % 6 == 5:
21	        op.then_inc(s.pe, 1)
22	    if h in (0, 6):
23	        nc.tensor.wait_ge(s.rx[f"key{h // 6}"], 16)
24	    for g in range(3):
25	        keys = rows_of(t["key_all"], h)[:, :, h // 2, 32 * g : 32 * g + 32].rearrange("p r (a i) -> p a r i", a=2)
26	        op = accumulate(nc, ps[:, 256 * g : 256 * g + 256], [(rows_of(t["qT"], h)[:, h // 2, :], keys)], start=False, stop=g != 0)
27	    op.then_inc(att["sc"], 1)
28	    nc.vector.wait_ge(att["sc"], ATT["sc"] + h + 1)
29	    nc.vector.tensor_reduce(t["max_sum"][:, h : h + 1], ps, AX.X, ALU.max, negate=True).then_inc(att["nm"], 1)
30	def exponential(k, n, h):
31	    nc, att, t = k.nc, k.s.att, k.t
32	    nc.scalar.wait_ge(att["nm"], ATT["nm"] + h + 1)
33	    if h >= 2:
34	        nc.scalar.wait_ge(att["st"], ATT["st"] + h - 1)
35	    nc.scalar.activation(
36	        out=t["prob"][0:LOC, h % 2, :], in_=k.arena.bank(2 * (h % 2), LOC, 768), func=ACT.Exp, bias=t["max_sum"][:, h : h + 1],
37	        accum_out=t["max_sum"][:, 12 + h : 13 + h],
38	    ).then_inc(att["ex"], 1)
39	def turn(k, n, h):
40	    nc, att, t = k.nc, k.s.att, k.t
41	    copied = "rc" if h % 2 else "mx"
42	    nc.tensor.wait_ge(att["ex"], ATT["ex"] + h + 1)
43	    if h >= 2:
44	        nc.tensor.wait_ge(att[copied], ATT[copied] + h // 2)
45	    for g in range(6):
46	        op = nc.tensor.transpose(k.arena.bank16(4 + h % 2, 128, 128, 128 * g), t["prob"][:, h % 2, 128 * g : 128 * g + 128], t["ident"][:])
47	    op.then_inc(att["st"], 1)
48	def copy(k, n, h):
49	    engine = k.nc.scalar if h % 2 else k.nc.vector
50	    att, t = k.s.att, k.t
51	    engine.wait_ge(att["st"], ATT["st"] + h + 1)
52	    if h >= 2:
53	        engine.wait_ge(att["av"], ATT["av"] + h - 1)
54	    dst, src = t["probT"][:, h % 2].rearrange("p g q -> p (g q)"), k.arena.bank16(4 + h % 2, 128, 768)
55	    if h % 2:
56	        k.nc.scalar.copy(dst, src).then_inc(att["rc"], 1)
57	    else:
58	        k.nc.vector.tensor_copy(dst, src).then_inc(att["mx"], 1)
59	def product(k, n, h):
60	    nc, s, att, t = k.nc, k.s, k.s.att, k.t
61	    if h in (0, 6):
62	        nc.tensor.wait_ge(s.rx[f"val{h // 6}"], 16)
63	    copied = "rc" if h % 2 else "mx"
64	    nc.tensor.wait_ge(att[copied], ATT[copied] + h // 2 + 1)
65	    ps = k.arena.bank(6, 128, HEAD, HEAD * h)
66	    accumulate(nc, ps, [(t["probT"][:, h % 2, g, :], t["value_all"][:, g, HEAD * h : HEAD * h + HEAD]) for g in range(6)]).then_inc(att["av"], 1)
67	def emit(k, n):
68	    nc, s, att, t = k.nc, k.s, k.s.att, k.t
69	    nc.tensor.wait_ge(s.act, n.act)
70	    nc.vector.memset(t["prob"][96:128], 0.0).then_inc(s.dve, 1)
71	    nc.scalar.wait_ge(s.dve, n.dve + 1)
72	    nc.tensor.wait_ge(s.dve, n.dve + 1)
73	    score(k, n, 0)
74	    score(k, n, 1)
75	    exponential(k, n, 0)
76	    for h in range(HEADS):
77	        if h + 1 < HEADS:
78	            exponential(k, n, h + 1)
79	        if h + 2 < HEADS:
80	            score(k, n, h + 2)
81	        if h == 1:
82	            conv.taps(k, n.pe, n.dve + 1, 0, 7)
83	        elif h == 3:
84	            conv.taps(k, n.pe + 2, n.dve + 2, 1, 7)
85	        elif h == 5:
86	            conv.taps(k, n.pe + 3, n.dve + 3, 2, 7)
87	        elif h == 7:
~~~

Where in lib/concourse does the race detector define RaceCondition?

~~~text
$ grep -rnE 'RaceCondition|race_detect|SemaphoreRace' lib/concourse
(library or docs, not printed)
~~~

conv.py line 8 is the one PE wait on dve in taps, and attend.py lines 15, 42, 44 and 64 give PE waits on other counters. The grep points to race_detector.pyi lines 41 to 44. Does PsumBankConflict there concern PE writing a bank which DVE reads?

~~~text
$ cat -n lib/concourse/race_detector.pyi | sed -n '36,70p'
(library or docs, not printed)
~~~

By the stub, PsumBankConflict covers accesses of two engines, reads too, that no order separates and that fall in the same bank of PSUM and the same quadrant of 32 partitions. The patch removes line 8 of src/ebf/conv.py alone. Does the run then stop at bank 7 in taps, and with which of the race detector's names?

The wait for dve in taps (src/ebf/conv.py line 8) guards the reuse of bank 7. In attention, taps of group 1 at head 3 has PE write the bank that DVE read at line 17 for group 0. Without the wait, PE's latest link to DVE before group 1 is score 5 waiting for exponential 3, which waits for the maximum of head 3; DVE emits that maximum before the group 0 multiply. The mx wait in turn 2 reaches just copy 0, also earlier. The read and the overwrite of bank 7 then have no order, so a race report is due.

~~~diff
--- a/src/ebf/conv.py
+++ b/src/ebf/conv.py
@@ -5,7 +5,6 @@
 from src.ebf.config import MID, NEAR, TAPS
 def taps(k, pe, dve, g, bank):
     nc, s, t = k.nc, k.s, k.t
-    nc.tensor.wait_ge(s.dve, dve)
     for c in range(4 * g, 4 * g + 4):
         u = t["uT"][:, c, :].rearrange("p (g q) -> p g q", g=3)
         op = accumulate(nc, k.arena.bank(bank, 128, MID, MID * (c % 4)), [(t["dg7"][:, c, j, :], u[:, :, j : j + NEAR]) for j in range(TAPS)])
~~~

Data race: a RaceCondition, likely PsumBankConflict, in bank 7 between the PE matmul at conv.py line 10 of group 1 and the DVE multiply at line 16 of group 0, lines after the patch.

~~~text
tile_stack_bertb_ebf_cerebras.py: 41 modules, 1873 lines
E   concourse.bass_interp.WorkerRaceCondition: Worker process crashed during simulation: 6 (exit code 1), 7 (exit code 1)
E   Worker 6 raised bass_rust.PsumBankConflict: PSUM bank conflict (core 5): PE WRITE(psum) and the earlier DVE READ(psum) both use PSUM bank 7, partitions 0-31, and nothing orders them: the earlier instruction is DVE instruction #152 and engine PE is only synchronized with DVE instructions through #151. Two engines may not access one 2048-byte PSUM bank within the same 32-partition quadrant at the same time, reads included and whether or not their bytes overlap (here partitions 0-127 on DVE and 0-127 on PE): the bank is one single-ported RAM per partition and the hardware does not arbitrate. On trn2 the NEFF runs to completion and NRT reports TRAINIUM_NC_ERROR_TYPE_PSUM_COLLISION (NRT_EXEC_COMPLETED_WITH_ERR, code 1004), a colliding read can return corrupted data and a colliding Activation or DVE write is mostly dropped; measured for every pairing of a PE write, an Activation read or write and a DVE read or write in one block, clean across quadrants and across banks. Order the two with a semaphore wait, or put them on different banks. (neuron-cc's scheduler fences such pairs, in a p
E   Prior Instruction I-3062 : DVE TensorTensor wait:S[pe]>=101 out=[dt.bfloat16@timed_kernel/gated_141_set:[[1224, 128], [1, 408]]] in=[dt.bfloat16@timed_kernel/aT_134_set+3:[[1440, 128], [40, 12], [1, 34]], dt.float32@psum_set+3584:[[4096, 128], [1, 408]]] op=AluOpType.mult  update:S[dve]++1 layer=timed_kernel
E   Current Instruction I-3122 :  PE Matmult out=[dt.float32@psum_set+3584:[[4096, 128], [1, 102]]] in=[dt.bfloat16@timed_kernel/uT_135_set+480:[[1440, 128], [40, 3], [1, 34]], dt.bfloat16@timed_kernel/dg7_129_set+3584:[[10752, 128], [1, 128]]] start_tensor_calc=True stop_tensor_calc=False tile_size=(128, 128) tile_position=(0, 0)  layer=timed_kernel
E   Prior READ AP: PhysicalAccessPattern(ap=[[4096, 128], [1, 408]], offset=3584, dtype=dt.float32, dynamic_ap_info=None, memref='psum', memsetref='psum_set', shape_register=None, bass_ap=None)
E   Current WRITE AP: PhysicalAccessPattern(ap=[[4096, 128], [1, 102]], offset=3584, dtype=dt.float32, dynamic_ap_info=None, memref='psum', memsetref='psum_set', shape_register=None, bass_ap=None)
E   Prior Instruction Traceback:
E     File "test_sim_stack_bertb_ebf_cerebras.py", line 1161, in test_tile_stack_bertb_ebf_cerebras
E       _rtest()
E     File "test_sim_stack_bertb_ebf_cerebras.py", line 867, in test_tile_stack_bertb_ebf_cerebras
E       _ret = tile_stack_bertb_ebf_cerebras_kernel(tc, ins, outs)
E     File "src/main.py:15, in tile_stack_bertb_ebf_cerebras_kernel
E       schedule__run(tc, ins, outs)
E     File "src/schedule.py:36, in schedule__run
E       n = schedule__ebf(k, n, pid)
E     File "src/schedule.py:83, in schedule__ebf
E       n = ebf_attend__emit(k, n)
E     File "src/ebf/attend.py:82, in ebf_attend__emit
E       ebf_conv__taps(k, n.pe, n.dve + 1, 0, 7)
E     File "src/ebf/conv.py:16, in ebf_conv__taps
E       nc.vector.tensor_tensor(t["gated"][:, chunks, :].rearrange("p c (g q) -> p c g q", g=3), a, conv, common_types__ALU.mult).then_inc(s.dve, 1)
E   Current Instruction Traceback:
E     File "test_sim_stack_bertb_ebf_cerebras.py", line 1161, in test_tile_stack_bertb_ebf_cerebras
E       _rtest()
E     File "test_sim_stack_bertb_ebf_cerebras.py", line 867, in test_tile_stack_bertb_ebf_cerebras
E       _ret = tile_stack_bertb_ebf_cerebras_kernel(tc, ins, outs)
E     File "src/main.py:15, in tile_stack_bertb_ebf_cerebras_kernel
E       schedule__run(tc, ins, outs)
E     File "src/schedule.py:36, in schedule__run
E       n = schedule__ebf(k, n, pid)
E     File "src/schedule.py:83, in schedule__ebf
E       n = ebf_attend__emit(k, n)
E     File "src/ebf/attend.py:84, in ebf_attend__emit
E       ebf_conv__taps(k, n.pe + 2, n.dve + 2, 1, 7)
E     File "src/ebf/conv.py:10, in ebf_conv__taps
E       op = common_mm__accumulate(nc, k.arena.bank(bank, 128, ebf_config__MID, ebf_config__MID * (c % 4)), [(t["dg7"][:, c, j, :], u[:, :, j : j + ebf_config__NEAR]) for j in range(ebf_config__TAPS)])
E     File "src/common/mm.py:3, in common_mm__accumulate
E       op = nc.tensor.matmul(out, lhsT, rhs, start=start and i == 0, stop=stop and i == len(pairs) - 1)
E   (The other workers' errors are in this exception's `raised`, and on stderr.)
1 failed
~~~

## Why

In the changed kernel all three groups of taps use PSUM bank 7 inside attention. Before group 1, PE waits at line 8 of src/ebf/conv.py until dve reaches attention's n.dve + 2, the count that the DVE multiply of group 0 gives once it has read the bank. With line 8 removed, the run stopped with PsumBankConflict on core 5: PE was synchronized with DVE through instruction 151, while instruction 152 was that read. The complete change passed; the runs do not isolate the moved tiles, the deferred norm_m or the rc counts.

To carry away: before the change and in the version that passed, PE waited on dve for the multiply that read a taps bank before a later taps group overwrote it, and with line 8 removed the changed kernel failed with a PSUM bank conflict.

Read before the verdict: src/ebf/plan.py:1-80, src/schedule.py:1-80, src/bertb/plan.py:1-80, src/ebf/attend.py:1-80, src/ebf/gate.py:1-70, src/ebf/project.py:1-72, src/bertb/attend.py:44-112, src/bertb/ffn.py:75-116, src/common/norm.py:1-50, src/bertb/output.py:1-40, src/ebf/merge.py:1-64, src/ebf/hand.py:1-30.
